# Will this change to a Trainium2 kernel pass its check?

The kernel runs 3 model parts in a row (qformer, siglip, santa) on the 8 cores of one Trainium2 chip. It is written with Tile and Bass and kept as a source tree under src/, which a build step joins into one file. The check builds it, runs it in the instruction-level simulator with the race detector on, and compares the outputs with a reference. The source before the change passes.

## The change

~~~diff
--- a/src/common/norm.py
+++ b/src/common/norm.py
@@ -46,12 +46,12 @@
         fill.pop(0)(s)
     pe.wait(a)
     a = pe.did(chain(nc, var, [(ones[:], sq[:, j, :]) for j in [*range(own), *range(twice)]]))
-    if fill:
-        fill.pop(0)(s)
     act.wait(a)
     a = act.did(nc.scalar.activation(rstd, var, ACT.Ln, scale=1.0 / (128 * n), bias=k.consts.eps(eps)))
     act.wait(a)
     a = act.did(nc.scalar.activation(rstd, rstd, ACT.Exp, scale=-0.5))
+    if fill:
+        fill.pop(0)(s)
     dve.wait(a, g)
     return out, dve.did(nc.vector.tensor_tensor(out, out, over(rstd, n), ALU.mult))
 
--- a/src/common/setup.py
+++ b/src/common/setup.py
@@ -17,6 +17,7 @@
         nc.vector.wait_ge(k.eye_sem, 16)
         s.dve.did(nc.vector.tensor_copy(c.ident[:], c.id32[:]))
         c.fill(k, s)
+        k.warm.fill(k, s)
         heads.zeros(k, s, p)
         s.pool.settle()
         s.pool.did(nc.gpsimd.memset(k.stack3.raw[:], 0.0))
--- /dev/null
+++ b/src/common/warm.py
@@ -0,0 +1,11 @@
+BANK = 7
+class Warm:
+    def __init__(self, put, dtype):
+        self.source = put("warm", [128, 512], dtype)
+    def fill(self, k, s):
+        s.pool.settle()
+        return s.pool.did(k.nc.gpsimd.memset(self.source[:], 1.0))
+def warm(k, n):
+    for _ in range(n):
+        k.nc.tensor.matmul(k.arena.bank(BANK), lhsT=k.consts.ones[:], rhs=k.warm.source[:], start=True, stop=True)
+
--- a/src/qformer/layer.py
+++ b/src/qformer/layer.py
@@ -3,34 +3,40 @@
 from src.common.lines import Section
 from src.common.matmul import blocks_of, fold
 from src.common.out_proj import project
+from src.common.warm import warm
 from src.qformer import cross_attention, heads, inputs, memory, residual, self_attention
 from src.qformer.plan import CROSS, MEMORY, SELF
 ALU = mybir.AluOpType
 BLOCKS = (128, 128, 128)
 def self_half(k, p):
     with Section(k, "q_self") as s:
+        warm(k, 8)
         marks = inputs.turn_x(k, s, p)
-        a = k.stack.turn(k, s, 7)
+        a = k.stack.turn(k, s, 6)
         for line in (s.act, s.dve, s.pool):
             line.wait(a)
         b = heads.mask_bias(k, s, p, "q_b_q", 0)
         s.act.wait(b)
         marks = self_attention.project(k, s, p, marks)
-        own = lambda s: inputs.turn_own(k, s, p, 7, a)
-        fill = [lambda s: memory.turn(k, s, p, own(s))]
+        fill = [lambda s: memory.turn(k, s, p, inputs.turn_own(k, s, p, 6, a))]
         self_attention.run(k, s, p, marks, fill)
     k.x.scatter("mix0", p.mix_got[0][:], p.mix_give[:])
-def out_half(k, p, n, w, names, before=None, fill=()):
-    with Section(k, f"q_out{n}") as s:
-        if before:
-            before(s)
-        ps, a = project(k, s, w, lambda c: p.mix_got[n][:, c, :], 8, 6, 0)
-        residual.close(k, s, p, ps, a, names, fill)
-    k.x.gather(f"x{n}", p.x_all[n][:], p.x_give[:].rearrange("p j t -> p (j t)"))
+def first_out(k, p):
+    with Section(k, "q_out0") as s:
+        keys = lambda b, *tiles: memory.keys(k, s, p, b, tiles)
+        keys(0, 0, 1)
+        ps, a = project(k, s, p.w_o, lambda c: p.mix_got[0][:, c, :], 8, 6, 0)
+        marks = []
+        def rest(s):
+            memory.keys_out(k, s, p, 0, marks[-1])
+            memory.keys_out(k, s, p, 1, keys(1, 0, 1, 2, 3))
+        fill = [lambda s: keys(0, 2), lambda s: marks.append(keys(0, 3)), rest]
+        residual.close(k, s, p, ps, a, ("q_g_a", "q_b_a", None), fill)
+    k.x.gather("x0", p.x_all[0][:], p.x_give[:].rearrange("p j t -> p (j t)"))
+    k.x.scatter("k", p.kT[:], p.k_give[:])
 def values(k, p):
-    k.x.scatter("k", p.kT[:], p.k_give[:])
     with Section(k, "q_values") as s:
-        a = k.stack2.turn(k, s, 5)
+        a = k.stack2.turn(k, s, 4)
         s.dve.wait(a)
         s.dve.did(k.nc.vector.tensor_tensor(p.xb[:], p.xb[:], k.wide("q_b_co", 32), ALU.add))
         s.pool.wait(a)
@@ -48,15 +54,17 @@
         marks = down(k, s, p.w_down, p.hid, marks, 6, BLOCKS, p.y_give, (3, 4, 5))
         s.hand(p.y_give, *marks)
         k.stack3.turn(k, s, 6)
+        warm(k, 12)
     k.x.scatter("y", p.y_got[:], p.y_give[:])
-def first_out(k, p):
-    fill = [lambda s: memory.keys(k, s, p, 1, (0, 1)), lambda s: memory.keys(k, s, p, 1, (2, 3))]
-    out_half(k, p, 0, p.w_o, ("q_g_a", "q_b_a", None), lambda s: memory.keys(k, s, p, 0, range(4)), fill)
-    values(k, p)
 def second_out(k, p):
-    out_half(k, p, 1, p.w_co, ("q_g_c", "q_b_c", "q_b_down"))
+    with Section(k, "q_out1") as s:
+        warm(k, 8)
+        ps, a = project(k, s, p.w_co, lambda c: p.mix_got[1][:, c, :], 8, 6, 0)
+        fill = [lambda s: warm(k, 2), lambda s: warm(k, 3), lambda s: warm(k, 14)]
+        residual.close(k, s, p, ps, a, ("q_g_c", "q_b_c", "q_b_down"), fill)
+    k.x.gather("x1", p.x_all[1][:], p.x_give[:].rearrange("p j t -> p (j t)"))
 def close(k, s, p):
     ps = k.arena.bank(0)[:, 0:192]
     a = s.pe.did(fold(k.nc, k.consts.ident, ps, p.y_got))
-    return residual.close(k, s, p, ps.rearrange("p (j t) -> p j t", t=32), a, ("q_g_m", "q_b_m", None), end=True)
+    return residual.close(k, s, p, ps.rearrange("p (j t) -> p j t", t=32), a, ("q_g_m", "q_b_m", None), [lambda s: warm(k, 2), lambda s: warm(k, 3), lambda s: warm(k, 4)], end=True)
 
--- a/src/qformer/memory.py
+++ b/src/qformer/memory.py
@@ -4,24 +4,24 @@
 def starts(c):
     return c // 2 * 192 + c % 2 * 64
 def turn(k, s, p, free):
-    for bank, (lo, hi) in zip(MEMORY, ((0, 8), (8, 11))):
-        if lo:
-            s.pe.wait(free)
-        ps, ins = turn_blocks(k, [p.mem_nat[:, 128 * j : 128 * j + 128] for j in range(lo, hi)], bank, 128)
+    for lo, hi in ((0, 8), (8, 11)):
+        s.pe.wait(free)
+        ps, ins = turn_blocks(k, [p.mem_nat[:, 128 * j : 128 * j + 128] for j in range(lo, hi)], MEMORY[0], 128)
         a = s.pe.did(ins)
         s.act.wait(a)
-        s.act.did(k.nc.scalar.copy(p.memT[:, lo:hi, :], ps))
+        free = s.act.did(k.nc.scalar.copy(p.memT[:, lo:hi, :], ps))
 def keys(k, s, p, b, tiles):
     nc, ps = k.nc, k.arena.bank(MEMORY[b])
     for t in tiles:
         at, here = starts(4 * b + t), ps[:, 128 * t : 128 * t + 128]
         chain(nc, here, [(p.w_ck[:, j, at : at + 128], p.memT[:, j, :]) for j in range(11)], stop=False)
         ins = nc.tensor.matmul(here, lhsT=p.rows[:, at : 128 + at], rhs=k.consts.ones[0:1, :], start=False, stop=True)
-    if 3 in tiles:
-        a = s.pe.did(ins)
-        s.act.wait(a)
-        a = s.act.did(nc.scalar.copy(p.k_give[:, 4 * b : 4 * b + 4, :], ps.rearrange("p (s r) -> p s r", r=128)))
-        s.hand(MEMORY[b], a)
+    return s.pe.did(ins)
+def keys_out(k, s, p, b, ready):
+    s.act.wait(ready)
+    ps = k.arena.bank(MEMORY[b])
+    a = s.act.did(k.nc.scalar.copy(p.k_give[:, 4 * b : 4 * b + 4, :], ps.rearrange("p (s r) -> p s r", r=128)))
+    s.hand(MEMORY[b], a)
 def values(k, s, p):
     nc = k.nc
     for b, bank in enumerate(MEMORY):
--- a/src/qformer/plan.py
+++ b/src/qformer/plan.py
@@ -1,8 +1,8 @@
 from src.common.arena import BF, F32
 from src.common.attend import Rings
 SELF = Rings(rows=(0, 1), shifted=(2, 3), sums=(5,), outputs=(4,))
-CROSS = Rings(rows=(0, 1), shifted=(2, 3), sums=(5, 7), outputs=(4, 6))
-MEMORY = (6, 7)
+CROSS = Rings(rows=(0, 1), shifted=(2, 3), sums=(5,), outputs=(4, 6))
+MEMORY = (6, 5)
 class Plan:
     def __init__(self, m):
         p = m.early.put
--- a/src/santa/layer.py
+++ b/src/santa/layer.py
@@ -3,7 +3,7 @@
 def turn_keys(k, p):
     with Section(k, "t_keys") as s:
         s.pool.did(k.nc.gpsimd.memset(p.q_got[:, 8:16, :], 0.0))
-        keys.turn(k, s, p, (4, 5, 6, 7))
+        keys.turn(k, s, p, (3, 4, 5, 6))
 def attention_half(k, p):
     dma = k.v_row_sem
     with Section(k, "t_new") as s:
@@ -18,7 +18,7 @@
 def out_half(k, p):
     nc, ones, ident = k.nc, k.consts.ones, k.consts.ident
     with Section(k, "t_out") as s:
-        ps = k.arena.bank(7)[0:96, 0:256]
+        ps = k.arena.bank(0)[0:96, 0:256]
         nc.tensor.matmul(ps, lhsT=ones[0:1, 0:96], rhs=p.rows[:, 128:384], start=True, stop=False)
         res = p.res_got[:].rearrange("p c (b i) -> p (c b) i", i=2)
         for i in range(2):
--- a/src/schedule.py
+++ b/src/schedule.py
@@ -7,6 +7,7 @@
 from src.common.rows_out import natural, store
 from src.common.setup import more_vectors, setup
 from src.common.stream import Stream
+from src.common.warm import Warm
 from src.common.vectors import Columns, Stack
 from src.qformer import layer as qformer
 from src.qformer import load as qformer_load
@@ -43,7 +44,7 @@
         self.stack, self.stack2, self.stack3 = Stack(put, "stack", 21), Stack(put, "stack2", 40), Stack(put, "stack3", 100)
         columns = Columns(self.stack, self.stack2, self.stack3)
         self.col, self.wide = columns.col, columns.wide
-        self.stream = Stream(self)
+        self.stream, self.warm = Stream(self), Warm(put, BF)
         self.y0_all = self.nc.dram_tensor("y0_all", [256, 768], BF)
         self.y1_all = self.nc.dram_tensor("y1_all", [256, 1152], BF)
 def between(k, p, s):
@@ -75,6 +76,7 @@
         st.after(p.mix_got[0])
         qformer_load.cross(k, p, st, pid)
         qformer.first_out(k, p)
+        qformer.values(k, p)
         st.after(p.x_all[0])
         qformer_load.late(k, p, st)
         siglip_load.vectors(k, k.stack3)
--- a/src/siglip/attention.py
+++ b/src/siglip/attention.py
@@ -9,7 +9,7 @@
 def project(k, s, p):
     nc, pe = k.nc, s.pe
     marks = []
-    for i, bank in enumerate((4, 5, 6, 7)):
+    for i, bank in enumerate((4, 5, 6, 3)):
         ps = k.arena.bank(bank)[0:108, 0:256]
         a = pe.did(chain(nc, ps, [(p.w_qkv[:, j, i, :], blocks_of(p.x_all[0], 32, j)) for j in range(9)]))
         bias = k.col(f"s_pack{i}", parts=108)
--- a/src/siglip/layer.py
+++ b/src/siglip/layer.py
@@ -3,6 +3,7 @@
 from src.common.lines import Section
 from src.common.matmul import blocks_of, fold
 from src.common.out_proj import project
+from src.common.warm import warm
 from src.siglip import attention as heads
 from src.siglip import residual
 from src.siglip.config import FF_BLOCKS
@@ -13,6 +14,7 @@
 def attention(k, p):
     with Section(k, "s_attention") as s:
         heads.run(k, s, p)
+        warm(k, 10)
     k.x.scatter("s_mix", p.mix_got[:], p.mix_give[:])
 def out(k, p):
     with Section(k, "s_out") as s:
@@ -27,6 +29,7 @@
         marks = up(k, s, p.w_up, lambda j: blocks_of(p.x_all[1], 32, j), 9, FF_BLOCKS, lambda m: bias(k, m), p.hid, (0, 1, 2))
         marks = down(k, s, p.w_down, p.hid, marks, 9, FF_BLOCKS, p.y_give, (3, 4, 5, 6))
         s.hand(p.y_give, *marks)
+        warm(k, 12)
     k.x.scatter("s_y", p.y_got[:], p.y_give[:])
 def close(k, s, p):
     ps = k.arena.bank(0)[:, 0:288]
--- a/src/siglip/plan.py
+++ b/src/siglip/plan.py
@@ -1,6 +1,6 @@
 from src.common.arena import BF, F32
 from src.common.attend import Rings
-ATTEND = Rings(rows=(0, 1), shifted=(2, 3), sums=(5,), outputs=(6, 7))
+ATTEND = Rings(rows=(0, 1), shifted=(2, 3), sums=(5,), outputs=(6, 4))
 class Plan:
     def __init__(self, m):
         p = m.siglip.put
--- a/src/siglip/residual.py
+++ b/src/siglip/residual.py
@@ -1,5 +1,6 @@
 from concourse import mybir
 from src.common.norm import layer_norm, total
+from src.common.warm import warm
 ALU = mybir.AluOpType
 def enter(k, s, p, y0T, ready):
     nc, wide = k.nc, k.wide
@@ -11,7 +12,7 @@
         s.dve.did(nc.vector.tensor_tensor(p.xb[:, lo:hi, :], y0T[:, 0 : hi - lo, :], wide("s_b_o", 32, lo, hi), ALU.add))
 def middle(k, s, p, ps, ready):
     nc, wide = k.nc, k.wide
-    out, a = layer_norm(k, s, total(k, ps, p.xb, p.r), [ready], 9, 0, 32, 1e-6, lambda lo, hi: wide("s_g_m", 32, lo, hi), 1)
+    out, a = layer_norm(k, s, total(k, ps, p.xb, p.r), [ready], 9, 0, 32, 1e-6, lambda lo, hi: wide("s_g_m", 32, lo, hi), 1, [lambda s: warm(k, 2), lambda s: warm(k, 3), lambda s: warm(k, 14)])
     s.dve.wait(a)
     a = s.dve.did(nc.vector.tensor_tensor(p.x_give[:], out, wide("s_b_m", 32), ALU.add))
     s.hand(p.x_give, a)
~~~

## Review

The change adds filler matmuls into PSUM bank 7 with no completion marks and moves other users off bank 7. In src/common/lines.py, the file that defines Section, what do did, wait, settle and hand do, and what happens to matmuls that have no mark when a Section ends?

~~~text
$ cat -n src/common/lines.py | sed -n '1,43p'
1	import re
2	class Line:
3	    def __init__(self, engine, sem):
4	        self.engine, self.sem, self.n = engine, sem, 0
5	    def did(self, ins):
6	        ins.then_inc(self.sem, 1)
7	        self.n += 1
8	        return self, self.n
9	    def wait(self, *marks):
10	        for line, n in marks:
11	            self.engine.wait_ge(line.sem, n)
12	    def settle(self):
13	        if self.n:
14	            self.engine.wait_ge(self.sem, self.n)
15	class Section:
16	    def __init__(self, k, name):
17	        self.k, self.name, self.done, self.handed = k, name, {}, set()
18	        nc = k.nc
19	        self.pe, self.act = Line(nc.tensor, k.sems["pe"]), Line(nc.scalar, k.sems["act"])
20	        self.dve, self.pool = Line(nc.vector, k.sems["dve"]), Line(nc.gpsimd, k.sems["pool"])
21	        self.lines = self.pe, self.act, self.dve, self.pool
22	    def hand(self, tensor, *marks):
23	        tensor = self.k.arena.psum[tensor] if isinstance(tensor, int) else tensor
24	        for line, n in marks:
25	            self.done.setdefault((line.sem, n), []).append(tensor[:])
26	        self.handed.add(tensor.name)
27	    def counted(self, sem, total, *tensors):
28	        self.done[(sem, total)] = [t[:] for t in tensors]
29	        self.handed |= {t.name for t in tensors}
30	    def __enter__(self):
31	        self.guard = self.k.tc.tile_critical(name=self.name, done=self.done)
32	        self.guard.__enter__()
33	        return self
34	    def __exit__(self, kind, value, trace):
35	        if kind is None:
36	            body = " ".join(map(str, self.k.nc.cur_bb.bb.instructions))
37	            named = dict.fromkeys(re.findall(r"sym_ap\(([^)]*)\)", body))
38	            tensors = self.k.arena.tensors
39	            rest = [tensors[n][:] for n in named if n in tensors and n not in self.handed]
40	            for line in self.lines:
41	                if line.n:
42	                    self.done.setdefault((line.sem, line.n), []).extend(rest)
43	        return self.guard.__exit__(kind, value, trace)
~~~

Section's exit keys all tensors it names and does not hand out, bank 7 and the warm tile included, to each line's last did, so unmarked trailing matmuls lie past the PE mark. The change places values after first_out in src/schedule.py. In src/qformer/layer.py, what does each Section do on which bank, and what order had the k scatter and x0 gather?

~~~text
$ cat -n src/qformer/layer.py | sed -n '1,61p'
1	from concourse import mybir
2	from src.common.ffn import down, up
3	from src.common.lines import Section
4	from src.common.matmul import blocks_of, fold
5	from src.common.out_proj import project
6	from src.qformer import cross_attention, heads, inputs, memory, residual, self_attention
7	from src.qformer.plan import CROSS, MEMORY, SELF
8	ALU = mybir.AluOpType
9	BLOCKS = (128, 128, 128)
10	def self_half(k, p):
11	    with Section(k, "q_self") as s:
12	        marks = inputs.turn_x(k, s, p)
13	        a = k.stack.turn(k, s, 7)
14	        for line in (s.act, s.dve, s.pool):
15	            line.wait(a)
16	        b = heads.mask_bias(k, s, p, "q_b_q", 0)
17	        s.act.wait(b)
18	        marks = self_attention.project(k, s, p, marks)
19	        own = lambda s: inputs.turn_own(k, s, p, 7, a)
20	        fill = [lambda s: memory.turn(k, s, p, own(s))]
21	        self_attention.run(k, s, p, marks, fill)
22	    k.x.scatter("mix0", p.mix_got[0][:], p.mix_give[:])
23	def out_half(k, p, n, w, names, before=None, fill=()):
24	    with Section(k, f"q_out{n}") as s:
25	        if before:
26	            before(s)
27	        ps, a = project(k, s, w, lambda c: p.mix_got[n][:, c, :], 8, 6, 0)
28	        residual.close(k, s, p, ps, a, names, fill)
29	    k.x.gather(f"x{n}", p.x_all[n][:], p.x_give[:].rearrange("p j t -> p (j t)"))
30	def values(k, p):
31	    k.x.scatter("k", p.kT[:], p.k_give[:])
32	    with Section(k, "q_values") as s:
33	        a = k.stack2.turn(k, s, 5)
34	        s.dve.wait(a)
35	        s.dve.did(k.nc.vector.tensor_tensor(p.xb[:], p.xb[:], k.wide("q_b_co", 32), ALU.add))
36	        s.pool.wait(a)
37	        heads.mask_bias(k, s, p, "q_b_cq", 1)
38	        memory.values(k, s, p)
39	    k.x.scatter("v", p.v[:], p.v_give[:])
40	def cross_half(k, p):
41	    with Section(k, "q_cross") as s:
42	        cross_attention.run(k, s, p)
43	    k.x.scatter("mix1", p.mix_got[1][:], p.mix_give[:])
44	def ffn(k, p, beside):
45	    with Section(k, "q_ffn") as s:
46	        beside(s)
47	        marks = up(k, s, p.w_up, lambda j: blocks_of(p.x_all[1], 32, j), 6, BLOCKS, lambda m: k.col("q_b_up", m), p.hid, (0, 1, 2))
48	        marks = down(k, s, p.w_down, p.hid, marks, 6, BLOCKS, p.y_give, (3, 4, 5))
49	        s.hand(p.y_give, *marks)
50	        k.stack3.turn(k, s, 6)
51	    k.x.scatter("y", p.y_got[:], p.y_give[:])
52	def first_out(k, p):
53	    fill = [lambda s: memory.keys(k, s, p, 1, (0, 1)), lambda s: memory.keys(k, s, p, 1, (2, 3))]
54	    out_half(k, p, 0, p.w_o, ("q_g_a", "q_b_a", None), lambda s: memory.keys(k, s, p, 0, range(4)), fill)
55	    values(k, p)
56	def second_out(k, p):
57	    out_half(k, p, 1, p.w_co, ("q_g_c", "q_b_c", "q_b_down"))
58	def close(k, s, p):
59	    ps = k.arena.bank(0)[:, 0:192]
60	    a = s.pe.did(fold(k.nc, k.consts.ident, ps, p.y_got))
61	    return residual.close(k, s, p, ps.rearrange("p (j t) -> p j t", t=32), a, ("q_g_m", "q_b_m", None), end=True)
~~~

The patch moves one fill in src/common/norm.py from after the chain on var to after the second activation. Which engine marks and waits surround the fill calls there, and which tiles and PSUM banks do they use?

~~~text
$ cat -n src/common/norm.py | sed -n '1,56p'
1	from concourse import mybir
2	from src.common.arena import BF, F32
3	from src.common.matmul import chain
4	ALU = mybir.AluOpType
5	ACT = mybir.ActivationFunctionType
6	class Norm:
7	    def __init__(self, put):
8	        self.cen, self.out, self.sq = put("n_cen", [128, 288], F32), put("n_out", [128, 288], F32), put("n_sq", [128, 288], BF)
9	        self.near, self.rstd = put("n_near", [128, 288], BF), put("n_rstd", [128, 32], F32)
10	def total(k, ps, xb, r):
11	    def make(view):
12	        out = r[:] if view is None else view
13	        ins = k.nc.vector.tensor_tensor(out, ps, xb[:], ALU.add)
14	        return (out, ins) if view is None else ins
15	    return make
16	def layer_norm(k, s, x, ready, own, twice, width, eps, gain, bank, fill=()):
17	    nc, norm, ones = k.nc, k.norm, k.consts.ones
18	    pe, act, dve, pool = s.pe, s.act, s.dve, s.pool
19	    n = own + twice
20	    view = lambda t, m: t[:, 0 : m * width].rearrange("p (j t) -> p j t", t=width)
21	    over = lambda ap, m: ap.unsqueeze(1).broadcast_to([128, m, width])
22	    cen, sq, out, rstd = view(norm.cen, own), view(norm.sq, own), view(norm.out, n), norm.rstd[:, 0:width]
23	    mean, var = (k.arena.bank(b)[:, 0:width] for b in (bank, bank + 1))
24	    fill, near = list(fill), x
25	    if callable(x):
26	        near, total = view(norm.near, own), x
27	        dve.wait(*ready)
28	        pe.wait(dve.did(total(near)))
29	        x, a = total(None)
30	        dve.wait(dve.did(a))
31	    else:
32	        pe.wait(*ready)
33	    if fill:
34	        fill.pop(0)(s)
35	    a = pe.did(chain(nc, mean, [(ones[:], near[:, j, :]) for j in [*range(own), *range(twice)]]))
36	    dve.wait(a)
37	    centered = dve.did(nc.vector.scalar_tensor_tensor(cen, over(mean, own), -1.0 / (128 * n), x, ALU.mult, ALU.add))
38	    pool.wait(centered)
39	    g = pool.did(nc.gpsimd.tensor_tensor(out[:, 0:own, :], cen, gain(0, own), ALU.mult))
40	    if twice:
41	        pool.settle()
42	        g = pool.did(nc.gpsimd.tensor_tensor(out[:, own:n, :], cen[:, 0:twice, :], gain(own, n), ALU.mult))
43	    dve.settle()
44	    a = dve.did(nc.vector.tensor_tensor(sq, cen, cen, ALU.mult))
45	    if fill:
46	        fill.pop(0)(s)
47	    pe.wait(a)
48	    a = pe.did(chain(nc, var, [(ones[:], sq[:, j, :]) for j in [*range(own), *range(twice)]]))
49	    if fill:
50	        fill.pop(0)(s)
51	    act.wait(a)
52	    a = act.did(nc.scalar.activation(rstd, var, ACT.Ln, scale=1.0 / (128 * n), bias=k.consts.eps(eps)))
53	    act.wait(a)
54	    a = act.did(nc.scalar.activation(rstd, rstd, ACT.Exp, scale=-0.5))
55	    dve.wait(a, g)
56	    return out, dve.did(nc.vector.tensor_tensor(out, out, over(rstd, n), ALU.mult))
~~~

For the Q-Former, MEMORY moves from (6, 7) to (6, 5) and turn now reuses one bank. What do turn, keys and values in src/qformer/memory.py wait on and hand over?

~~~text
$ cat -n src/qformer/memory.py | sed -n '1,35p'
1	from src.common.matmul import chain
2	from src.common.turn import turn_blocks
3	from src.qformer.plan import MEMORY
4	def starts(c):
5	    return c // 2 * 192 + c % 2 * 64
6	def turn(k, s, p, free):
7	    for bank, (lo, hi) in zip(MEMORY, ((0, 8), (8, 11))):
8	        if lo:
9	            s.pe.wait(free)
10	        ps, ins = turn_blocks(k, [p.mem_nat[:, 128 * j : 128 * j + 128] for j in range(lo, hi)], bank, 128)
11	        a = s.pe.did(ins)
12	        s.act.wait(a)
13	        s.act.did(k.nc.scalar.copy(p.memT[:, lo:hi, :], ps))
14	def keys(k, s, p, b, tiles):
15	    nc, ps = k.nc, k.arena.bank(MEMORY[b])
16	    for t in tiles:
17	        at, here = starts(4 * b + t), ps[:, 128 * t : 128 * t + 128]
18	        chain(nc, here, [(p.w_ck[:, j, at : at + 128], p.memT[:, j, :]) for j in range(11)], stop=False)
19	        ins = nc.tensor.matmul(here, lhsT=p.rows[:, at : 128 + at], rhs=k.consts.ones[0:1, :], start=False, stop=True)
20	    if 3 in tiles:
21	        a = s.pe.did(ins)
22	        s.act.wait(a)
23	        a = s.act.did(nc.scalar.copy(p.k_give[:, 4 * b : 4 * b + 4, :], ps.rearrange("p (s r) -> p s r", r=128)))
24	        s.hand(MEMORY[b], a)
25	def values(k, s, p):
26	    nc = k.nc
27	    for b, bank in enumerate(MEMORY):
28	        ps = k.arena.bank(bank)[:, 0:384]
29	        chain(nc, ps, [(p.memT[:, j, :], p.w_cv[:, j, 384 * b : 384 * b + 384]) for j in range(11)], stop=False)
30	        a = s.pe.did(nc.tensor.matmul(ps, lhsT=k.consts.ones[0:1, :], rhs=p.rows[:, 768 + 384 * b : 1152 + 384 * b], start=False, stop=True))
31	        give = p.v_give[:].rearrange("p (j e) c -> p j e c", e=2)
32	        line, copy = (s.dve, nc.vector.tensor_copy) if b else (s.act, nc.scalar.copy)
33	        line.wait(a)
34	        for e in range(2):
35	            line.did(copy(give[:, 2 * b : 2 * b + 2, e, :], ps.rearrange("p (j c) -> p j c", c=192)[:, :, 64 * e : 64 * e + 128]))
~~~

Rings of banks feed the attention. In src/common/attend.py, how do the sums, outputs and rows rings wait before a bank is used again, given that CROSS sums shrink to bank 5 and outputs stay 4 and 6?

~~~text
$ cat -n src/common/attend.py | sed -n '1,80p'
1	from concourse import mybir
2	from src.common.arena import BF, F32
3	from src.common.matmul import chain
4	ALU = mybir.AluOpType
5	ACT = mybir.ActivationFunctionType
6	class Rings:
7	    def __init__(self, rows, shifted, sums, outputs):
8	        self.rows, self.shifted, self.sums, self.outputs = rows, shifted, sums, outputs
9	    def banks(self):
10	        return [*self.rows, *self.shifted, *self.sums, *self.outputs]
11	def attend(k, s, units, tiles, values, scale, rings, scratch, finish, fill=()):
12	    nc, ones, ident = k.nc, k.consts.ones, k.consts.ident
13	    pe, act, dve = s.pe, s.act, s.dve
14	    diag, pT, maxes, recip = scratch
15	    pieces = -(-tiles // 4)
16	    each = tiles // pieces
17	    value, value_marks = values
18	    fill, read, turned, exped, freed, summed = list(fill), [], [], [], [], []
19	    def maxima(u):
20	        q, keys, ready = units[u]
21	        pe.wait(*ready)
22	        for c in range(pieces):
23	            i = u * pieces + c
24	            if i >= len(rings.rows):
25	                pe.wait(read[i - len(rings.rows)])
26	            ps = k.arena.bank(rings.rows[i % len(rings.rows)])[:, 0 : 128 * each]
27	            a = pe.did(nc.tensor.matmul(ps, lhsT=q, rhs=keys[:, 128 * each * c : 128 * each * (c + 1)], start=True, stop=True))
28	            dve.wait(a)
29	            read.append(dve.did(nc.vector.tensor_reduce(maxes[:, 2 * u + c : 2 * u + c + 1], ps, mybir.AxisListType.X, ALU.max)))
30	        top, a = maxes[:, 2 * u : 2 * u + 1], read[-1]
31	        if pieces == 2:
32	            dve.wait(a)
33	            a = dve.did(nc.vector.tensor_tensor(top, top, maxes[:, 2 * u + 1 : 2 * u + 2], ALU.max))
34	        dve.wait(a)
35	        turned.append(dve.did(nc.vector.tensor_scalar(diag[:, u, :], ident[:], top, -1.0, ALU.mult, ALU.mult)))
36	    def weights(u):
37	        q, keys, _ = units[u]
38	        pe.wait(turned[u])
39	        for c in range(pieces):
40	            i = u * pieces + c
41	            if i >= len(rings.shifted):
42	                pe.wait(exped[i - len(rings.shifted)])
43	            ps = k.arena.bank(rings.shifted[i % len(rings.shifted)])[:, 0 : 128 * each]
44	            shift = diag[:, u, :].unsqueeze(1).broadcast_to([128, each, 128])
45	            nc.tensor.matmul(ps, lhsT=ones[:], rhs=shift, start=True, stop=False)
46	            for t in range(each):
47	                at = 128 * (each * c + t)
48	                ins = nc.tensor.matmul(ps[:, 128 * t : 128 * t + 128], lhsT=keys[:, at : at + 128], rhs=q, start=False, stop=t == each - 1)
49	            a = pe.did(ins)
50	            act.wait(a)
51	            exped.append(act.did(nc.scalar.activation(pT[:, u, each * c : each * (c + 1), :], ps, ACT.Exp, scale=scale)))
52	    def weigh(u):
53	        if u >= len(rings.sums):
54	            pe.wait(summed[u - len(rings.sums)])
55	        if u >= len(rings.outputs):
56	            pe.wait(freed[u - len(rings.outputs)])
57	        total = k.arena.bank(rings.sums[u % len(rings.sums)])[:, 0:128]
58	        for c in range(pieces):
59	            pe.wait(exped[u * pieces + c])
60	            pairs = [(ones[:], pT[:, u, t, :]) for t in range(each * c, each * (c + 1))]
61	            ins = chain(nc, total, pairs, start=c == 0, stop=c == pieces - 1)
62	        a = pe.did(ins)
63	        r = recip[:, 128 * (u % 4) : 128 * (u % 4) + 128]
64	        dve.wait(a)
65	        summed.append(dve.did(nc.vector.reciprocal(r, total)))
66	        pe.wait(*value_marks)
67	        parts = value(u, 0).shape[1]
68	        o = k.arena.bank(rings.outputs[u % len(rings.outputs)])[0:parts, 0:128]
69	        a = pe.did(chain(nc, o, [(value(u, t), pT[:, u, t, :]) for t in range(tiles)]))
70	        freed.append(finish(u, o, r, (summed[u], a)))
71	    n = len(units)
72	    for step in range(n + 2):
73	        if step < n:
74	            maxima(step)
75	        if fill:
76	            fill.pop(0)(s)
77	        if 0 <= step - 1 < n:
78	            weights(step - 1)
79	        if 0 <= step - 2:
80	            weigh(step - 2)
~~~

In attend, weights waits for turned[u] before the first write to each shifted bank, and PE has by then also passed the ready waits of maxima; whether these waits cover bank 3 as a projection bank is to be checked; outputs bank 4 rests on value_marks. In src/siglip/attention.py, which mark does each projection read and value turn give, and who waits on it?

~~~text
$ cat -n src/siglip/attention.py | sed -n '1,45p'
1	from concourse import mybir
2	from src.common.arena import BF
3	from src.common.attend import attend
4	from src.common.matmul import blocks_of, chain
5	from src.siglip.config import SCALE
6	from src.siglip.plan import ATTEND
7	ALU = mybir.AluOpType
8	ACT = mybir.ActivationFunctionType
9	def project(k, s, p):
10	    nc, pe = k.nc, s.pe
11	    marks = []
12	    for i, bank in enumerate((4, 5, 6, 7)):
13	        ps = k.arena.bank(bank)[0:108, 0:256]
14	        a = pe.did(chain(nc, ps, [(p.w_qkv[:, j, i, :], blocks_of(p.x_all[0], 32, j)) for j in range(9)]))
15	        bias = k.col(f"s_pack{i}", parts=108)
16	        if i % 2:
17	            s.act.wait(a)
18	            marks.append(s.act.did(nc.scalar.activation(p.qk[:, i, :], ps, ACT.Identity, bias=bias)))
19	        else:
20	            s.dve.wait(a)
21	            marks.append(s.dve.did(nc.vector.tensor_scalar(p.qk[:, i, :], ps, bias, None, ALU.add)))
22	    return marks
23	def turn_values(k, s, p, ready):
24	    ps = k.arena.bank(4, BF)[:, 0:352].rearrange("p (t i c) -> p t i c", t=2, c=44)
25	    s.pe.wait(*ready)
26	    for t in range(2):
27	        for i in range(4):
28	            ins = k.nc.tensor.transpose(ps[:, t, i, :], p.qk[64:108, i, 128 * t : 128 * t + 128], k.consts.ident[64:108, 64:108])
29	    a = s.pe.did(ins)
30	    s.act.wait(a)
31	    return s.act.did(k.nc.scalar.copy(p.v[:].rearrange("p t (i c) -> p t i c", c=36), ps[:, :, :, 8:44]))
32	def run(k, s, p):
33	    marks = project(k, s, p)
34	    values = []
35	    fill = [lambda s: None, lambda s: values.append(turn_values(k, s, p, marks))]
36	    units = [(p.qk[0:72, 2 * h, 128 * a : 128 * a + 128], p.qk[0:72, 2 * h + 1, :], marks[2 * h : 2 * h + 2]) for h in range(2) for a in range(2)]
37	    value = lambda u, t: p.v[:, t, 72 * (u // 2) : 72 * (u // 2) + 72]
38	    give = p.mix_give[:].rearrange("p s (h t) -> p s h t", h=2)
39	    def finish(u, o, r, marks):
40	        s.dve.wait(*marks)
41	        out = give[:, 4 * (u % 2) : 4 * (u % 2) + 4, u // 2, :]
42	        halves = [ap.rearrange("p (s t) -> p s t", t=32) for ap in (o, r[0:72, :])]
43	        return s.dve.did(k.nc.vector.tensor_tensor(out, *halves, ALU.mult))
44	    a = attend(k, s, units, 2, (value, values), SCALE, ATTEND, k.attn.views(4, 2), finish, fill)
45	    s.hand(p.mix_give, a)
~~~

In siglip, turn_values waits all four projection marks before weights(1) writes bank 3, and weigh takes value_marks before bank 4 is an output. The hazard of stack turn, own turn and memory.turn all on bank 6 in q_self is open. In src/qformer/inputs.py, what does turn_own wait on and return, and which banks does turn_x use?

~~~text
$ cat -n src/qformer/inputs.py | sed -n '1,20p'
1	from concourse import mybir
2	from src.common.turn import turn_blocks
3	ALU = mybir.AluOpType
4	def turn_x(k, s, p):
5	    nc = k.nc
6	    xT = p.xT[:].rearrange("p j (c i) -> p j c i", i=32)
7	    marks = []
8	    for g, (rows, tokens, slots) in enumerate(((96, slice(0, 12), slice(0, 8)), (80, slice(12, 32), slice(0, 4)), (80, slice(12, 32), slice(4, 8)))):
9	        ps, ins = turn_blocks(k, [p.x_nat[g][:, 128 * j : 128 * j + 128] for j in range(6)], g, rows)
10	        a = s.pe.did(ins)
11	        line, copy = (s.act, nc.scalar.copy) if g == 1 else (s.dve, nc.vector.tensor_copy)
12	        line.wait(a)
13	        marks.append(line.did(copy(xT[:, :, slots, tokens], ps.rearrange("p j (c i) -> p j c i", c=slots.stop - slots.start))))
14	    return marks
15	def turn_own(k, s, p, bank, free):
16	    s.pe.wait(free)
17	    ps, ins = turn_blocks(k, [p.x_own[:, 128 * j : 128 * j + 128] for j in range(6)], bank, 32)
18	    a = s.pe.did(ins)
19	    s.dve.wait(a)
20	    return s.dve.did(k.nc.vector.tensor_tensor(p.xb[:], ps, k.wide("q_b_o", 32), ALU.add))
~~~

Stack.turn is called on bank 6, then 4, then 6 in the changed code. In src/common/vectors.py, which reader of the bank does its returned mark stand for?

~~~text
$ cat -n src/common/vectors.py | sed -n '1,31p'
1	from src.common.arena import BF, F32
2	from src.common.lines import Section
3	class Stack:
4	    def __init__(self, put, name, rows, dtype=BF):
5	        self.rows, self.used, self.at, self.parts = rows, 0, {}, []
6	        self.raw = put(name + "_raw", [rows, 128], dtype)
7	        self.cols = put(name + "_cols", [128, rows], F32)
8	    def add(self, name, src, rows, width=128, start=0, same_rows=False):
9	        if not same_rows:
10	            self.at[name] = (self.used, rows)
11	            self.used += rows
12	        r0 = self.at[name][0]
13	        assert self.used <= self.rows, name
14	        self.parts.append((self.raw[r0 : r0 + rows, start : start + width], src.rearrange("(r w) -> r w", w=width)))
15	    def turn(self, k, s, bank):
16	        ps = k.arena.bank(bank, BF)[:, 0 : self.rows]
17	        a = s.pe.did(k.nc.tensor.transpose(ps, self.raw[:], k.consts.ident[0 : self.rows, 0 : self.rows]))
18	        s.dve.wait(a)
19	        return s.dve.did(k.nc.vector.tensor_copy(self.cols[:], ps))
20	class Columns:
21	    def __init__(self, *stacks):
22	        self.stacks = stacks
23	    def find(self, name):
24	        return next((st.cols, *st.at[name]) for st in self.stacks if name in st.at)
25	    def col(self, name, i=0, parts=128, start=0):
26	        cols, c, _ = self.find(name)
27	        return cols[start : start + parts, c + i : c + i + 1]
28	    def wide(self, name, width, lo=0, hi=None):
29	        cols, c, rows = self.find(name)
30	        hi = rows if hi is None else hi
31	        return cols[:, c + lo : c + hi].unsqueeze(2).broadcast_to([128, hi - lo, width])
~~~

The new first_out hands its fills to residual.close and needs all three to run before the Section ends. In src/qformer/residual.py, which fills does close pass on, and which layer_norm bank?

~~~text
$ cat -n src/qformer/residual.py | sed -n '1,17p'
1	from concourse import mybir
2	from src.common.norm import layer_norm, total
3	ALU = mybir.AluOpType
4	def close(k, s, p, ps, ready, names, fill=(), end=False):
5	    nc, dve, wide = k.nc, s.dve, k.wide
6	    gain, bias, following = names
7	    out, mark = layer_norm(k, s, total(k, ps, p.xb, p.r), [ready], 6, 0, 32, 1e-5, lambda lo, hi: wide(gain, 32, lo, hi), 1, fill)
8	    dve.wait(mark)
9	    if end:
10	        return dve.did(nc.vector.tensor_tensor(p.y0T[:], out, wide(bias, 32), ALU.add))
11	    a = dve.did(nc.vector.tensor_tensor(p.x_give[:], out, wide(bias, 32), ALU.add))
12	    s.hand(p.x_give, a)
13	    dve.did(nc.vector.tensor_tensor(p.xb[:], out, wide(bias, 32), ALU.add))
14	    if following:
15	        dve.settle()
16	        dve.did(nc.vector.tensor_tensor(p.xb[:], p.xb[:], wide(following, 32), ALU.add))
17	    return a
~~~

CROSS now takes sums from bank 5 alone. In src/qformer/cross_attention.py, which bank does the projection take, and which marks cover its readers before weigh writes bank 5?

~~~text
$ cat -n src/qformer/cross_attention.py | sed -n '1,13p'
1	from src.common.attend import attend
2	from src.common.matmul import blocks_of, chain
3	from src.qformer import heads
4	from src.qformer.config import SCALE
5	from src.qformer.plan import CROSS
6	def run(k, s, p):
7	    ps = k.arena.bank(5)[:, 0:256]
8	    a = s.pe.did(chain(k.nc, ps, [(p.w_cq[:, j, :], blocks_of(p.x_all[0], 32, j)) for j in range(6)]))
9	    marks = heads.queries(k, s, p, ps, a, "q_b_cq", 1)
10	    kT = p.kT[:].rearrange("p r c -> p (r c)")
11	    units = [(p.qz[:, u, :], kT, marks[u]) for u in range(3)]
12	    a = attend(k, s, units, 8, (lambda u, t: p.v[:, t, :], []), SCALE, CROSS, k.attn.views(3, 8), heads.finish(k, s, p))
13	    s.hand(p.mix_give, a)
~~~

In src/qformer/cross_attention.py line 7 takes bank 5 for a projection. The heads module gives queries, mask_bias and finish to these Sections. In src/qformer/heads.py, which engine does the cross finish run on?

~~~text
$ cat -n src/qformer/heads.py | sed -n '1,33p'
1	from concourse import mybir
2	ALU = mybir.AluOpType
3	ACT = mybir.ActivationFunctionType
4	def queries(k, s, p, ps, ready, name, which):
5	    nc, act, dve, col, m = k.nc, s.act, s.dve, k.col, k.col("mask")
6	    low, up = slice(0, 64), slice(64, 128)
7	    dve.wait(ready)
8	    a = dve.did(nc.vector.tensor_scalar(p.qz[low, 0, :], ps[low, 0:128], col(name, parts=64), None, ALU.add))
9	    act.wait(ready)
10	    b = act.did(nc.scalar.activation(p.qz[up, 1, :], ps[up, 128:256], ACT.Identity, bias=col(name, parts=64, start=64)))
11	    c = dve.did(nc.vector.tensor_scalar(p.qz[low, 2, :], ps[low, 128:256], col(name, parts=64), m[low, :], ALU.add, ALU.mult))
12	    bias = p.masked_bias[up, which : which + 1]
13	    d = act.did(nc.scalar.activation(p.qz[up, 2, :], ps[up, 0:128], ACT.Identity, bias=bias, scale=m[up, :]))
14	    return [a], [b], [c, d]
15	def zeros(k, s, p):
16	    for rows, u in ((slice(64, 128), 0), (slice(0, 64), 1)):
17	        s.pool.settle()
18	        s.pool.did(k.nc.gpsimd.memset(p.qz[rows, u, :], 0.0))
19	def mask_bias(k, s, p, name, which):
20	    s.pool.settle()
21	    return s.pool.did(k.nc.gpsimd.tensor_tensor(p.masked_bias[:, which : which + 1], k.col(name), k.col("mask"), ALU.mult))
22	def finish(k, s, p):
23	    nc, dve, m = k.nc, s.dve, k.col("mask")
24	    g = p.mix_give[:].rearrange("p s t -> p (s t)")
25	    def run(u, o, r, marks):
26	        dve.wait(*marks)
27	        if u < 2:
28	            rows = slice(64 * u, 64 * u + 64)
29	            return dve.did(nc.vector.tensor_tensor(g[rows, 128 * u : 128 * u + 128], o[rows, :], r[rows, :], ALU.mult))
30	        for rows, cols in ((slice(0, 64), slice(128, 256)), (slice(64, 128), slice(0, 128))):
31	            a = dve.did(nc.vector.scalar_tensor_tensor(g[rows, cols], o[rows, :], m[rows, :], r[rows, :], ALU.mult, ALU.mult))
32	        return a
33	    return run
~~~

Cross marks c and d are waited in maxima(2) ahead of weigh(0), closing bank 5. Trailing matmuls past a mark stay open.

## Verdict

1. The change adds unmarked matmuls on bank 7, moves other work off it, splits keys from keys_out, and delays the third layer_norm fill.
2. q_self, bank 6: turn_own waits for the stack copy (vectors.py 19) and returns its DVE mark; memory.turn waits for that, then for its first ACT copy. SELF omits bank 6. Closed.
3. q_out0: ps uses bank 0, layer_norm banks 1 and 2, keys banks 6 and 5. Before, ACT waited inside keys; now keys_out waits for the PE mark. Three fills meet three pops. Closed.
4. q_values: bank 4 for the stack, 6 and 5 for values. Closed.
5. q_cross, bank 5: maxima(2) waits for c and d, which follow a and b on DVE and ACT, before weigh(0); later sums wait for summed. Closed.
6. s_attention: turn_values waits for all four marks before weights(1) writes bank 3; weigh waits for the value copy before bank 4 becomes an output. This overlap weighs most and comes out safe.
7. Warm's matmuls past the last PE mark: the changed lines leave bank 7 without a reader, and the source is filled in setup. They add no increments. How Tile treats such a tail was not read: open, likely harmless because PE runs in order.
8. Memory: the warm tile takes 1024 bytes per partition; the region it falls in was not read, so this is open, likely fitting.

Forecast: passes.

## The check

~~~text
tile_stack_qformer_siglip_santa.py: 42 modules, 1274 lines
Relative error of output 0 in the simulator: 3.462e-03
Relative error of output 1 in the simulator: 4.529e-03
Relative error of output 2 in the simulator: 5.235e-03
1 passed
~~~

## What the pass rests on

The changed kernel passed, with errors below 5.3e-03 in three outputs. Bank 6 now serves both halves of memory.turn, so the ACT copy's mark became a guard. Which exact lines in the changed src/qformer/memory.py carry that mark to the second PE wait?

~~~text
$ cat -n src/qformer/memory.py | sed -n '1,26p'
1	from src.common.matmul import chain
2	from src.common.turn import turn_blocks
3	from src.qformer.plan import MEMORY
4	def starts(c):
5	    return c // 2 * 192 + c % 2 * 64
6	def turn(k, s, p, free):
7	    for lo, hi in ((0, 8), (8, 11)):
8	        s.pe.wait(free)
9	        ps, ins = turn_blocks(k, [p.mem_nat[:, 128 * j : 128 * j + 128] for j in range(lo, hi)], MEMORY[0], 128)
10	        a = s.pe.did(ins)
11	        s.act.wait(a)
12	        free = s.act.did(k.nc.scalar.copy(p.memT[:, lo:hi, :], ps))
13	def keys(k, s, p, b, tiles):
14	    nc, ps = k.nc, k.arena.bank(MEMORY[b])
15	    for t in tiles:
16	        at, here = starts(4 * b + t), ps[:, 128 * t : 128 * t + 128]
17	        chain(nc, here, [(p.w_ck[:, j, at : at + 128], p.memT[:, j, :]) for j in range(11)], stop=False)
18	        ins = nc.tensor.matmul(here, lhsT=p.rows[:, at : 128 + at], rhs=k.consts.ones[0:1, :], start=False, stop=True)
19	    return s.pe.did(ins)
20	def keys_out(k, s, p, b, ready):
21	    s.act.wait(ready)
22	    ps = k.arena.bank(MEMORY[b])
23	    a = s.act.did(k.nc.scalar.copy(p.k_give[:, 4 * b : 4 * b + 4, :], ps.rearrange("p (s r) -> p s r", r=128)))
24	    s.hand(MEMORY[b], a)
25	def values(k, s, p):
26	    nc = k.nc
~~~

The transposes come from turn_blocks in src/common/turn.py. Does that helper hold a wait of its own that would stand between the two turns on bank 6?

~~~text
$ cat -n src/common/turn.py | sed -n '1,15p'
1	from src.common.arena import BF
2	def turn_blocks(k, views, bank, rows):
3	    n = len(views)
4	    assert n * rows <= 1024
5	    ps = k.arena.bank(bank, BF)[:, 0 : n * rows].rearrange("p (j r) -> p j r", r=rows)
6	    for j, v in enumerate(views):
7	        ins = k.nc.tensor.transpose(ps[:, j, :], v, k.consts.ident[0:rows, 0:rows])
8	    return ps, ins
9	def turn_back(k, views, bank, cols):
10	    n = len(views)
11	    assert n <= 8
12	    ps = k.arena.bank(bank, BF)[0:cols, 0 : 128 * n]
13	    for j, v in enumerate(views):
14	        ins = k.nc.tensor.transpose(ps[:, 128 * j : 128 * j + 128], v, k.consts.ident[:])
15	    return ps, ins
~~~

Line 12 of src/qformer/memory.py carries the ACT copy's mark to the PE wait on line 8, and turn_blocks in src/common/turn.py lines 2 to 8 has no wait. Does taking the mark away let the second transposes overwrite bank 6 under the first copy?

The change put both memory turns on MEMORY[0], bank 6, where they had two banks. Line 12 of src/qformer/memory.py keeps the mark of the first ACT copy in free, and line 8 makes PE wait for it before the second transposes. Without the assignment, free remains the mark of the own turn's DVE read, which is already reached, so PE goes straight from the first eight transposes to the next three and writes the first 384 columns of bank 6 while ACT may still read them. The race detector should report a data race between PE and ACT on bank 6.

~~~diff
--- a/src/qformer/memory.py
+++ b/src/qformer/memory.py
@@ -9,7 +9,7 @@
         ps, ins = turn_blocks(k, [p.mem_nat[:, 128 * j : 128 * j + 128] for j in range(lo, hi)], MEMORY[0], 128)
         a = s.pe.did(ins)
         s.act.wait(a)
-        free = s.act.did(k.nc.scalar.copy(p.memT[:, lo:hi, :], ps))
+        s.act.did(k.nc.scalar.copy(p.memT[:, lo:hi, :], ps))
 def keys(k, s, p, b, tiles):
     nc, ps = k.nc, k.arena.bank(MEMORY[b])
     for t in tiles:
~~~

Data race: the race detector should raise RaceCondition on bank6 in Section q_self, with the PE transposes of the second turn against the ACT copy at src/qformer/memory.py line 12.

~~~text
tile_stack_qformer_siglip_santa.py: 42 modules, 1274 lines
E   concourse.bass_interp.WorkerRaceCondition: Worker process crashed during simulation: 1 (exit code 1), 2 (exit code 1), 3 (exit code 1), 4 (exit code 1), 5 (exit code 1), 6 (exit code 1), 7 (exit code 1), 8 (exit code 1)
E   Worker 1 raised bass_rust.PsumBankConflict: PSUM bank conflict (core 0): Activation READ(bank6) and the earlier PE WRITE(bank6) both use PSUM bank 6, partitions 0-31, and nothing orders them: the earlier instruction is PE instruction #71 and engine Activation is only synchronized with PE instructions through #68. Two engines may not access one 2048-byte PSUM bank within the same 32-partition quadrant at the same time, reads included and whether or not their bytes overlap (here partitions 0-127 on PE and 0-127 on Activation): the bank is one single-ported RAM per partition and the hardware does not arbitrate. On trn2 the NEFF runs to completion and NRT reports TRAINIUM_NC_ERROR_TYPE_PSUM_COLLISION (NRT_EXEC_COMPLETED_WITH_ERR, code 1004), a colliding read can return corrupted data and a colliding Activation or DVE write is mostly dropped; measured for every pairing of a PE write, an Activation read or write and a DVE read or write in one block, clean across quadrants and across banks. Order the two with a semaphore wait, or put them on different banks. (neuron-cc's scheduler fence
E   Prior Instruction I-393 :  PE Matmult out=[dt.bfloat16@bank6_set+256:[[1024, 128], [1, 128]]] in=[dt.bfloat16@timed_kernel/ident_95_set:[[128, 128], [1, 128]], dt.bfloat16@timed_kernel/mem_nat_118_set+1280:[[1408, 128], [1, 128]]] start_tensor_calc=True stop_tensor_calc=True is_transpose=True tile_size=(128, 128) tile_position=(0, 0)  update:S[line_pe]++1 layer=timed_kernel
E   Current Instruction I-389 : ACT TensorCopy wait:S[line_pe]>=11 out=[dt.bfloat16@timed_kernel/memT_132_set:[[1408, 128], [1, 1024]]] in=[dt.bfloat16@bank6_set:[[1024, 128], [1, 1024]]]  update:S[line_act]++1 layer=timed_kernel
E   Prior WRITE AP: PhysicalAccessPattern(ap=[[1024, 128], [1, 128]], offset=256, dtype=dt.bfloat16, dynamic_ap_info=None, memref='bank6', memsetref='bank6_set', shape_register=None, bass_ap=None)
E   Current READ AP: PhysicalAccessPattern(ap=[[1024, 128], [1, 1024]], offset=0, dtype=dt.bfloat16, dynamic_ap_info=None, memref='bank6', memsetref='bank6_set', shape_register=None, bass_ap=None)
E   Prior Instruction Traceback:
E     File "test_sim_stack_qformer_siglip_santa.py", line 1161, in test_tile_stack_qformer_siglip_santa
E       _rtest()
E     File "test_sim_stack_qformer_siglip_santa.py", line 867, in test_tile_stack_qformer_siglip_santa
E       _ret = tile_stack_qformer_siglip_santa_kernel(tc, ins, outs)
E     File "src/main.py:13, in tile_stack_qformer_siglip_santa_kernel
E       schedule__run(tc, ins, outs)
E     File "src/schedule.py:74, in schedule__run
E       qformer_layer__self_half(k, p)
E     File "src/qformer/layer.py:22, in qformer_layer__self_half
E       qformer_self_attention__run(k, s, p, marks, fill)
E     File "src/qformer/self_attention.py:28, in qformer_self_attention__run
E       a = common_attend__attend(k, s, units, 2, (value, [values]), qformer_config__SCALE, qformer_plan__SELF, k.attn.views(3, 2), qformer_heads__finish(k, s, p), fill)
E     File "src/common/attend.py:76, in common_attend__attend
E       fill.pop(0)(s)
E     File "src/qformer/layer.py:21, in <lambda>
E       fill = [lambda s: qformer_memory__turn(k, s, p, qformer_inputs__turn_own(k, s, p, 6, a))]
E     File "src/qformer/memory.py:9, in qformer_memory__turn
E       ps, ins = common_turn__turn_blocks(k, [p.mem_nat[:, 128 * j : 128 * j + 128] for j in range(lo, hi)], qformer_plan__MEMORY[0], 128)
E     File "src/common/turn.py:7, in common_turn__turn_blocks
E       ins = k.nc.tensor.transpose(ps[:, j, :], v, k.consts.ident[0:rows, 0:rows])
E   Current Instruction Traceback:
E     File "test_sim_stack_qformer_siglip_santa.py", line 1161, in test_tile_stack_qformer_siglip_santa
E       _rtest()
E     File "test_sim_stack_qformer_siglip_santa.py", line 867, in test_tile_stack_qformer_siglip_santa
E       _ret = tile_stack_qformer_siglip_santa_kernel(tc, ins, outs)
E     File "src/main.py:13, in tile_stack_qformer_siglip_santa_kernel
E       schedule__run(tc, ins, outs)
E     File "src/schedule.py:74, in schedule__run
E       qformer_layer__self_half(k, p)
E     File "src/qformer/layer.py:22, in qformer_layer__self_half
E       qformer_self_attention__run(k, s, p, marks, fill)
E     File "src/qformer/self_attention.py:28, in qformer_self_attention__run
E       a = common_attend__attend(k, s, units, 2, (value, [values]), qformer_config__SCALE, qformer_plan__SELF, k.attn.views(3, 2), qformer_heads__finish(k, s, p), fill)
...
E       fill = [lambda s: qformer_memory__turn(k, s, p, qformer_inputs__turn_own(k, s, p, 6, a))]
E     File "src/qformer/memory.py:12, in qformer_memory__turn
E       s.act.did(k.nc.scalar.copy(p.memT[:, lo:hi, :], ps))
E   (The other workers' errors are in this exception's `raised`, and on stderr.)
1 failed
~~~

## Why

In src/qformer/memory.py the change puts both halves of memory.turn on bank 6. Line 12 stores the mark of the ACT copy into p.memT in free, and line 8 makes PE wait for it before the second transposes. With this the check passed; with only that assignment removed, worker 1 raised PsumBankConflict on bank 6, between a PE transpose of the second turn and the ACT copy at line 12, with nothing to order them. The runs do not isolate the other bank moves or the warm matmuls on bank 7. The try's forecast slipped on the error name: RaceCondition was expected, PsumBankConflict came. In memory.turn, the second transposes held when PE first waited for the mark of the latest read of their bank, and failed when free still carried the mark of an earlier read.

Read before the verdict: src/common/lines.py:1-43, src/qformer/layer.py:1-61, src/common/norm.py:1-56, src/qformer/memory.py:1-35, src/common/attend.py:1-80, src/siglip/attention.py:1-45, src/qformer/inputs.py:1-20, src/common/vectors.py:1-31, src/qformer/residual.py:1-17, src/qformer/cross_attention.py:1-13, src/qformer/heads.py:1-33.
